# Will this change to a Trainium2 kernel pass its check?

The kernel runs 3 model parts in a row (gptneo, difft, gpt2xl) on the 8 cores of one Trainium2 chip. It is written with Tile and Bass and kept as a source tree under src/, which a build step joins into one file. The check builds it, runs it in the instruction-level simulator with the race detector on, and compares the outputs with a reference. The source before the change passes.

## The change

~~~diff
--- a/src/common/exchange.py
+++ b/src/common/exchange.py
@@ -4,7 +4,7 @@
     def __init__(self, mesh, name, tiles):
         self.mesh, self.name, self.tiles, self.waited, self.arrived = mesh, name, tiles, False, {}
         ctx = mesh.ctx
-        self.ready = ctx.tc.alloc_semaphore(f"ready_{name}")
+        self.ready = ctx.tc.alloc_semaphore(f"ready_{name}", fresh=True)
         local, done = mesh.sent(), {}
         with ctx.tc.tile_critical(name=f"open_{name}", done=done):
             signal = ctx.nc.gpsimd.remote_sem_update_broadcast(self.ready, local, release=[t[:] for t in tiles], bir_kernel_barrier=GROUPS if mesh.first else None)
@@ -13,7 +13,7 @@
         mesh.first = False
     def _send(self, piece, send, **pattern):
         ctx, tile = self.mesh.ctx, self.tiles[piece]
-        arrived, local, done = ctx.tc.alloc_semaphore(f"got_{self.name}_{piece}"), self.mesh.sent(), {}
+        arrived, local, done = ctx.tc.alloc_semaphore(f"got_{self.name}_{piece}", fresh=True), self.mesh.sent(), {}
         with ctx.tc.tile_critical(name=f"send_{self.name}_{piece}", done=done):
             if not self.waited:
                 ctx.nc.gpsimd.wait_ge(self.ready, self.all_ready)
--- a/src/schedule.py
+++ b/src/schedule.py
@@ -74,4 +74,7 @@
     with ctx.tc.manual_schedule():
         for _, phase in PHASES:
             phase(ctx)
+    never = ctx.tc.alloc_semaphore("never")
+    with ctx.tc.tile_critical():
+        ctx.nc.sync.wait_ge(never, 1)
 
~~~

## Review

Nothing has been printed yet beyond the change itself, which adds fresh=True to two alloc_semaphore requests and a final wait on a semaphore named never. This look asks how src/common/exchange.py opens, sends and waits, and which semaphores each step uses.

~~~text
$ cat -n src/common/exchange.py | sed -n '1,70p'
1	from src.common.types import GROUPS
2	SENT_RING = 8
3	class Exchange:
4	    def __init__(self, mesh, name, tiles):
5	        self.mesh, self.name, self.tiles, self.waited, self.arrived = mesh, name, tiles, False, {}
6	        ctx = mesh.ctx
7	        self.ready = ctx.tc.alloc_semaphore(f"ready_{name}")
8	        local, done = mesh.sent(), {}
9	        with ctx.tc.tile_critical(name=f"open_{name}", done=done):
10	            signal = ctx.nc.gpsimd.remote_sem_update_broadcast(self.ready, local, release=[t[:] for t in tiles], bir_kernel_barrier=GROUPS if mesh.first else None)
11	            done[(local, signal.ins.local_sem_inc())] = [t[:] for t in tiles]
12	        self.all_ready = signal.ins.remote_sem_inc()
13	        mesh.first = False
14	    def _send(self, piece, send, **pattern):
15	        ctx, tile = self.mesh.ctx, self.tiles[piece]
16	        arrived, local, done = ctx.tc.alloc_semaphore(f"got_{self.name}_{piece}"), self.mesh.sent(), {}
17	        with ctx.tc.tile_critical(name=f"send_{self.name}_{piece}", done=done):
18	            if not self.waited:
19	                ctx.nc.gpsimd.wait_ge(self.ready, self.all_ready)
20	            go = ctx.nc.gpsimd.remote_dma_broadcast_einops(tile[:], send, arrived, local, **pattern)
21	            done[(local, go.ins.local_sem_inc())] = [tile[:], send]
22	        self.waited, self.arrived[piece] = True, (arrived, go.ins.remote_sem_inc())
23	    def wait(self, engine, piece):
24	        if piece in self.arrived:
25	            (sem, count), here, tile = self.arrived.pop(piece), self.mesh.sent(), self.tiles[piece][:]
26	            with self.mesh.ctx.tc.tile_critical(name=f"wait_{self.name}_{piece}", done={(here, 1): [tile]}):
27	                engine.clobber_nop([engine.lower_ap(tile)])
28	                engine.wait_ge(sem, count).then_inc(here, 1)
29	    def scatter(self, piece, send):
30	        self._send(piece, send, rearrange="R p S f -> S p R f")
31	    def gather(self, piece, send):
32	        self._send(piece, send, repeat="R p f -> S p R f")
33	class Mesh:
34	    def __init__(self, ctx):
35	        self.ctx, self.first, self.count = ctx, True, 0
36	        self.ring = [ctx.tc.alloc_semaphore(f"sent_{i}") for i in range(SENT_RING)]
37	    def sent(self):
38	        self.count += 1
39	        return self.ring[self.count % SENT_RING]
40	    def open(self, name, tiles):
41	        return Exchange(self, name.replace(".", "_"), tiles)
42	def gather_dram(ctx, recv, send, stream=None):
43	    with ctx.tc.collective(replica_groups=GROUPS, shared_outs=[recv], sems=1, stream=stream) as cc:
44	        (arrived,) = cc.sems
45	        count = cc.remote_dma_broadcast_einops(recv, send, remote_sem=arrived, repeat="R p f -> S R p f")
46	        cc.wait_inc(arrived, count, acquire=[recv])
~~~

The last look showed ready, got and sent semaphores, with the ready wait at line 19 and the got wait at line 28 of src/common/exchange.py. This look asks where the libraries define fresh and alloc_semaphore and how a semaphore that is never signalled is treated.

~~~text
$ grep -rnE 'fresh|def alloc_semaphore|never_sem|unsatisf|never (met|reached|incremented)' lib/concourse
(library or docs, not printed)
~~~

The grep pointed to lib/concourse/tile_rust.pyi lines 734 to 749 for alloc_semaphore with fresh and for the count of fresh ids left; it did not show how an unsignalled wait is treated. This look asks when fresh refuses and what the poison set is.

~~~text
$ cat -n lib/concourse/tile_rust.pyi | sed -n '700,772p'
(library or docs, not printed)
~~~

The docstring showed that fresh=True avoids the ids in the poison set of the context; the lines did not show what happens when no fresh id is left, nor how a wait without an increment is treated. This look asks which function in src/schedule.py receives the added wait and whether anything follows it.

~~~text
$ cat -n src/schedule.py | sed -n '1,80p'
1	from src.common import consts
2	from src.common.order import chain, run, weave
3	from src.difft import attn as d_attn, ffn as d_ffn, finish as d_finish, load as d_load, oproj as d_oproj, qkv as d_qkv
4	from src.gpt2xl import attn as x_attn, ffn as x_ffn, load as x_load, oproj as x_oproj, qkv as x_qkv
5	from src.gptneo import attn as g_attn, ffn as g_ffn, finish as g_finish, load as g_load, oproj as g_oproj, qkv as g_qkv
6	def start(c):
7	    g_load.rows(c)
8	    consts.make(c)
9	    g_load.columns(c)
10	    g_load.weights(c)
11	    g_qkv.layer_norm(c)
12	    g_load.more_columns(c)
13	    run(g_load.residual(c))
14	    d_load.small(c)
15	    x_load.small(c)
16	def g_qa(c):
17	    run(g_qkv.qkv(c, "a"))
18	def g_qb(c):
19	    weave(g_qkv.qkv(c, "b"), (chain(g_attn.attention(c, "a"), g_oproj.project(c, "a")), 1, 1.2))
20	def g_ob(c):
21	    run(g_attn.attention(c, "b"))
22	    weave(g_oproj.project(c, "b"), (g_oproj.middle(c, "a"), 1, 2))
23	def g_fa(c):
24	    weave(chain(g_ffn.up(c, "a"), g_ffn.down(c, "a")), (g_oproj.middle(c, "b"), 10, 3))
25	def g_ub(c):
26	    d_load.weights1(c)
27	    weave(g_ffn.up(c, "b"), (g_finish.finish(c, "a"), 6, 2))
28	def g_db(c):
29	    d_load.weights2(c)
30	    weave(g_ffn.down(c, "b"), (chain(d_qkv.qkv(c, "a"), d_attn.attention(c, "a"), d_oproj.project(c, "a")), 1, 1.2))
31	def d_fa(c):
32	    weave(x_load.keys(c), (d_oproj.middle(c, "a"), 3, 3))
33	    weave(chain(d_ffn.up(c, "a"), d_ffn.down(c, "a")), (g_finish.finish(c, "b"), 8, 3))
34	def d_qb(c):
35	    x_load.weights1(c)
36	    weave(d_qkv.qkv(c, "b"), (x_first(c), 3, 1))
37	def x_first(c):
38	    yield from d_finish.finish(c, "a")
39	    yield from x_qkv.first_norm(c)
40	    yield True
41	    yield from d_finish.out(c, "a")
42	def d_ab(c):
43	    x_load.values(c)
44	    weave(chain(d_attn.attention(c, "b"), d_oproj.project(c, "b")), (x_qkv.qkv(c), 1, 0.5))
45	def x_a(c):
46	    x_load.weights2(c)
47	    weave(chain(x_attn.attention(c), x_oproj.project(c)), (d_oproj.middle(c, "b"), 9, 3))
48	def d_fb(c):
49	    x_load.weights3(c)
50	    weave(chain(d_ffn.up(c, "b"), d_ffn.down(c, "b")), (x_oproj.middle(c), 4, 3))
51	def x_f(c):
52	    run(x_ffn.up(c), x_ffn.down(c))
53	def end(c):
54	    run(d_finish.finish(c, "b"), d_finish.out(c, "b"))
55	    x_ffn.finish(c)
56	PHASES = [
57	    ("load", lambda c: start(c)),
58	    ("g.qa", lambda c: g_qa(c)),
59	    ("g.qb", lambda c: g_qb(c)),
60	    ("g.ob", lambda c: g_ob(c)),
61	    ("g.fa", lambda c: g_fa(c)),
62	    ("g.ub", lambda c: g_ub(c)),
63	    ("g.db", lambda c: g_db(c)),
64	    ("d.fa", lambda c: d_fa(c)),
65	    ("d.qb", lambda c: d_qb(c)),
66	    ("d.ab", lambda c: d_ab(c)),
67	    ("x.a", lambda c: x_a(c)),
68	    ("d.fb", lambda c: d_fb(c)),
69	    ("x.f", lambda c: x_f(c)),
70	    ("end", lambda c: end(c)),
71	]
72	ORDER = [name for name, _ in PHASES]
73	def trace(ctx):
74	    with ctx.tc.manual_schedule():
75	        for _, phase in PHASES:
76	            phase(ctx)
~~~

The earlier docstring left open whether any part of the source reaches the new semaphore or frees semaphores early. This look asks which lines of src/ allocate, free, increment or wait on semaphores, and which lines call the schedule.

~~~text
$ grep -rnE 'alloc_semaphore|free_semaphores|then_inc|wait_ge|wait_inc|never|tile_critical|manual_schedule|schedule|TileContext|nc\.sync' src
src/main.py:2:from src import schedule
src/main.py:12:    last = schedule.ORDER[-1]
src/main.py:15:        ctx.open(stack, buffers, schedule.ORDER)
src/main.py:16:        schedule.trace(ctx)
src/schedule.py:74:    with ctx.tc.manual_schedule():
src/common/output.py:15:        nc.sync.dma_start(out=out[g * 128 : (g + 1) * 128, :].rearrange("(r i) d -> r i d", r=8), in_=recv[:, j * own : (j + 1) * own, :])
src/common/stream.py:5:        self.ctx, self.sems, self.next = ctx, [ctx.tc.alloc_semaphore(f"stream_{i}") for i in range(RING)], 0
src/common/stream.py:9:        with tc.tile_critical(name=f"load_{self.next}", done={(sem, 16 * len(pieces)): [tile[:]]}):
src/common/stream.py:11:                self.ctx.nc.sync.dma_start(out=out, in_=in_).then_inc(sem, 16)
src/common/exchange.py:7:        self.ready = ctx.tc.alloc_semaphore(f"ready_{name}")
src/common/exchange.py:9:        with ctx.tc.tile_critical(name=f"open_{name}", done=done):
src/common/exchange.py:16:        arrived, local, done = ctx.tc.alloc_semaphore(f"got_{self.name}_{piece}"), self.mesh.sent(), {}
src/common/exchange.py:17:        with ctx.tc.tile_critical(name=f"send_{self.name}_{piece}", done=done):
src/common/exchange.py:19:                ctx.nc.gpsimd.wait_ge(self.ready, self.all_ready)
src/common/exchange.py:26:            with self.mesh.ctx.tc.tile_critical(name=f"wait_{self.name}_{piece}", done={(here, 1): [tile]}):
src/common/exchange.py:28:                engine.wait_ge(sem, count).then_inc(here, 1)
src/common/exchange.py:36:        self.ring = [ctx.tc.alloc_semaphore(f"sent_{i}") for i in range(SENT_RING)]
src/common/exchange.py:46:        cc.wait_inc(arrived, count, acquire=[recv])
src/gpt2xl/ffn.py:32:    nc.sync.dma_start(out=ctx.outs[2].rearrange("(r j) d -> r j d", j=n), in_=recv[0:OWNERS, :, :])
~~~

The two results showed that src/schedule.py trace holds the phases, that src/main.py line 16 calls it, and that no grep line for then_inc names a semaphore called never; lines 5, 7, 16 and 36 are the allocations listed. This look asks where the libraries define tile_critical, deadlock handling and the size of the semaphore pool.

~~~text
$ grep -rnE 'def tile_critical|def manual_schedule|[Dd]eadlock|semaphore pool|out of semaphores|NUM_SEMAPHORES|num_semaphores|poison_sem|semaphore.poison' lib/concourse
(library or docs, not printed)
~~~

The grep over src/ showed src/main.py line 16 calling schedule.trace; it did not show what is traced before or after that call. This look asks what src/main.py does before and after it.

~~~text
$ cat -n src/main.py | sed -n '1,40p'
1	from contextlib import ExitStack
2	from src import schedule
3	from src.common import consts
4	from src.common.ctx import Ctx
5	from src.difft import config as difft
6	from src.gpt2xl import config as gpt2xl
7	from src.gptneo import config as gptneo
8	def input_shard_spec():
9	    return {**gptneo.SHARDS, **difft.SHARDS, **gpt2xl.SHARDS}
10	def tile_stack_gptneo_difft_gpt2xl_kernel(tc, ins, outs):
11	    ctx = Ctx(tc, ins, outs)
12	    last = schedule.ORDER[-1]
13	    buffers = {**gptneo.BUFFERS, **difft.BUFFERS, **gpt2xl.BUFFERS, **{n: (size, "load", last) for n, size in consts.BUFFERS.items()}}
14	    with ExitStack() as stack:
15	        ctx.open(stack, buffers, schedule.ORDER)
16	        schedule.trace(ctx)
~~~

src/main.py line 16 calls schedule.trace last within lines 1 to 16, and the library grep pointed to lib/concourse/tile_rust.pyi line 849 for tile_critical. Open hazards are the wait on never (deadlock or refusal) and the supply of fresh ids. What does tile_critical require of a section outside manual_schedule, without done?

~~~text
$ cat -n lib/concourse/tile_rust.pyi | sed -n '845,915p'
(library or docs, not printed)
~~~

The earlier lines left open how the supply of semaphores is bounded and how an unmet wait is judged. This look asks which documentation pages speak of fresh semaphores, of the number of semaphores, and of a wait that no instruction increments.

~~~text
$ grep -rnE 'fresh|256 semaphores|poison|no increment|never incremented|nothing increments|[Dd]eadlock|hang|semaphores (left|are left|per)' docs
(library or docs, not printed)
~~~

Lines 845 to 864 of lib/concourse/tile_rust.pyi showed that name and done of tile_critical are optional and gave no other requirement; the documentation grep pointed to docs/SKILL.md line 168 for critical sections in 02-tile.md. What do the lines there on critical sections and on allocating semaphores demand?

~~~text
$ grep -rnE 'tile_critical|alloc_semaphore|Critical sections|fresh=True|fresh_semaphores_left' docs/trainium-docs/programming-models/02-tile.md
(library or docs, not printed)
~~~

The grep pointed to lines 116 to 173 of docs/trainium-docs/programming-models/02-tile.md for critical sections. What does a section without done wait for, and does any rule there release or reject a wait that no increment serves?

~~~text
$ cat -n docs/trainium-docs/programming-models/02-tile.md | sed -n '116,182p'
(library or docs, not printed)
~~~

The documentation grep gave 256 hardware semaphores per NeuronCore (docs/SKILL.md line 55), which is not a count of fresh ids. Which lines of src/ open, scatter and gather exchanges?

~~~text
$ grep -rnE '\.open\(|\.scatter\(|\.gather\(|Mesh\(|gather_dram\(|^RING|^ *RING' src
src/main.py:15:        ctx.open(stack, buffers, schedule.ORDER)
src/common/ctx.py:20:        self.stream, self.mesh = Stream(self), Mesh(self)
src/common/output.py:12:    exchange.gather_dram(ctx, recv[:, :, :], rows[:], stream="out")
src/common/stream.py:2:RING = 24
src/common/shared.py:12:        self.exchange = ctx.mesh.open(recv, self.all)
src/common/shared.py:18:        self.exchange.gather(p, self.mine[p][:].rearrange("p k n -> p (k n)"))
src/common/shared.py:30:        self.exchange = ctx.mesh.open(recv, self.all)
src/common/shared.py:36:            self.exchange.scatter(p, self.parts[p][:].rearrange("p s d n -> p s (d n)"))
src/common/exchange.py:42:def gather_dram(ctx, recv, send, stream=None):
src/gpt2xl/ffn.py:31:    exchange.gather_dram(ctx, recv[:, :, :], rows[:], stream="out")
~~~

The section rules showed that the body is raw Bass; no line there supplies a missing increment. The src/ grep gave exchange openings in src/common/shared.py lines 12 and 30, not the number of exchanges, so the supply of fresh ids stays open. Does the check stop at the wait on never?

## Verdict

1. The change makes the ready and got semaphores fresh (src/common/exchange.py lines 7 and 16) and adds, after the loop in src/schedule.py lines 74 to 76, a critical section in which nc.sync waits for never >= 1.
2. Before, trace ended with the phases; src/main.py line 16 calls it last.
3. Fresh ids: lib/concourse/tile_rust.pyi lines 734 to 747 say that fresh=True avoids the ids in the poison set of the context. The counts and waits at lines 19, 22 and 28 of exchange.py are untouched. How many fresh ids the kernel needs and has was not read, so a refusal for lack of ids stays open; it is likely the smaller risk, given the 256 on the core, of which some are reserved (docs/SKILL.md line 55 gives the 256).
4. Increment of never: the grep over src/ shows then_inc only at stream.py line 11 and exchange.py line 28, on other semaphores. Remote operations in exchange.py lines 10 and 20 name ready, arrived and sent semaphores. The new handle is local to trace and passed only to the wait.
5. Clearing: the grep over src/ shows no free_semaphores, and a clear cannot raise the semaphore to 1.
6. Heaviest risk: the sync engine stands at this wait for ever. 02-tile.md lines 118 to 122 give the section entry waits but no rule that supplies the increment. No build rule that rejects such a wait was read, so that stays open; either the build or the simulator likely stops on it as a deadlock.

Forecast: deadlock.

## The check

~~~text
tile_stack_gptneo_difft_gpt2xl.py: 38 modules, 1268 lines
E   concourse.bass_interp.DeadlockException: Deadlock detected!
Core 1 deadlocked waiting for Sem198 (never), sem=0 is_ge 1 in I-5195
Core 1 deadlocked waiting for Sem97 (barrier_Pool_Activation_PE_DVE_SP_release), sem=0 is_ge 1 in I-9384
Core 1 deadlocked waiting for Sem97 (barrier_Pool_Activation_PE_DVE_SP_release), sem=0 is_ge 1 in I-9382
Core 1 deadlocked waiting for Sem97 (barrier_Pool_Activation_PE_DVE_SP_release), sem=0 is_ge 1 in I-9380
Core 1 deadlocked waiting for Sem96 (barrier_Pool_Activation_PE_DVE_SP_gather), sem=3 is_ge 4 in I-9388
(cores stuck: [0, 1, 2, 3, 4, 5, 6, 7]; every core's waits and its program are in check.log)
1 failed
~~~

## Finding the cause

The run answered the question: core 1 waits for Sem198 (never) at 0 for 1 in I-5195, and all 8 cores are stuck. This look asks which lines of check.log name that semaphore or instruction, and whether any line there increments it.

~~~text
$ grep -rnE '\(never\)|Sem198|\bnever\b|I-5195\b' check.log
17: Core 1 deadlocked waiting for Sem198 (never), sem=0 is_ge 1 in instruction I-5195
389: Core 3 deadlocked waiting for Sem198 (never), sem=0 is_ge 1 in instruction I-5195
761: Core 2 deadlocked waiting for Sem198 (never), sem=0 is_ge 1 in instruction I-5195
1133: Core 0 deadlocked waiting for Sem198 (never), sem=0 is_ge 1 in instruction I-5195
1505: Core 6 deadlocked waiting for Sem198 (never), sem=0 is_ge 1 in instruction I-5195
1877: Core 4 deadlocked waiting for Sem198 (never), sem=0 is_ge 1 in instruction I-5195
2249: Core 7 deadlocked waiting for Sem198 (never), sem=0 is_ge 1 in instruction I-5195
2621: Core 5 deadlocked waiting for Sem198 (never), sem=0 is_ge 1 in instruction I-5195
~~~

The check named never among the semaphores with unmet waits; the diff gave its allocation and its wait, but no search of the changed tree for that name has been printed. This look asks which lines of src/ name never.

~~~text
$ grep -rnE never src
src/schedule.py:77:    never = ctx.tc.alloc_semaphore("never")
src/schedule.py:79:        ctx.nc.sync.wait_ge(never, 1)
~~~

The output showed lines 77 and 79 of src/schedule.py but not the lines around them. This look asks how the end of trace reads and what the exact lines to remove are.

~~~text
$ cat -n src/schedule.py | sed -n '70,82p'
70	    ("end", lambda c: end(c)),
71	]
72	ORDER = [name for name, _ in PHASES]
73	def trace(ctx):
74	    with ctx.tc.manual_schedule():
75	        for _, phase in PHASES:
76	            phase(ctx)
77	    never = ctx.tc.alloc_semaphore("never")
78	    with ctx.tc.tile_critical():
79	        ctx.nc.sync.wait_ge(never, 1)
~~~

The looks answered: check.log shows each of cores 0 to 7 waiting for never in I-5195, and src/ names never at lines 77 and 79 of src/schedule.py, with no increment. This patch removes lines 77 to 79 and keeps both fresh=True arguments. Does the kernel pass without the section?

The message names Sem198 (never), at 0 where I-5195 on SP needs 1, on each of cores 0 to 7. The added lines 77 to 79 of src/schedule.py allocate never and make nc.sync wait for it after the phases. The grep over src/ finds the name at lines 77 and 79 only, as allocation and wait, so nothing increments it and SP stays there. The other messages of core 1 fit one missing engine: the gather semaphore of barrier_Pool_Activation_PE_DVE_SP stands at 3 of 4, and three waits on its release semaphore stand at 0 of 1. SP is likely the missing arrival. The fresh=True arguments in src/common/exchange.py are not named by any of these messages. Line 79 set it off.

~~~diff
--- a/src/schedule.py
+++ b/src/schedule.py
@@ -74,7 +74,4 @@
     with ctx.tc.manual_schedule():
         for _, phase in PHASES:
             phase(ctx)
-    never = ctx.tc.alloc_semaphore("never")
-    with ctx.tc.tile_critical():
-        ctx.nc.sync.wait_ge(never, 1)
 
~~~

The kernel likely passes: without the wait SP reaches the closing barrier, the build already accepted the fresh semaphores in the failing run, and the waits in src/common/exchange.py are otherwise unchanged. The remaining risk is a fault after the former stop, likely small.

~~~text
tile_stack_gptneo_difft_gpt2xl.py: 38 modules, 1265 lines
Relative error of output 0 in the simulator: 4.373e-03
Relative error of output 1 in the simulator: 6.222e-03
Relative error of output 2 in the simulator: 7.378e-03
1 passed
~~~

## Why

The change ended trace in src/schedule.py with a critical section in which nc.sync waits for never to reach 1, while src/ named never only in its allocation at line 77 and that wait at line 79. The run of the changed kernel stopped with never at 0 in I-5195 on all 8 cores. Core 1 also showed a barrier gather semaphore at 3 of 4; that SP was the missing arrival is likely, but not shown. Removing lines 77 to 79 and keeping both fresh=True arguments gave a pass; that run removed allocation, section and wait together, so the deadlock message is what singles out the wait. Here the kernel that ended with a wait on a semaphore nothing incremented deadlocked, and the kernel without that wait passed, with fresh=True or without it.

Read before the verdict: src/common/exchange.py:1-70, lib/concourse/tile_rust.pyi:700-772, src/schedule.py:1-80, src/main.py:1-40, lib/concourse/tile_rust.pyi:845-915, docs/trainium-docs/programming-models/02-tile.md:116-182.
